# Will this change to a Trainium2 kernel pass its check?

The kernel runs 3 model parts in a row (gptneo, yuan, nllbd) on the 8 cores of one Trainium2 chip. It is written with Tile and Bass and kept as a source tree under src/, which a build step joins into one file. The check builds it, runs it in the instruction-level simulator with the race detector on, and compares the outputs with a reference. The source before the change passes.

## The change

~~~diff
--- a/src/common/arena.py
+++ b/src/common/arena.py
@@ -22,7 +22,9 @@
         ("p0", [128, 128], F32), ("p1", [128, 128], F32), ("pn", [128, 256], BF16), ("pt", [128, 256], BF16),
         ("pd", [128, 8, 256], BF16),
     )),
-    (E, 8192, (("y1_all", [128, 16, 70], F32),)),
+    (E, 8192, (
+        ("all_x1", [128, 8, 70], F32), ("parts_z", [128, 8, 128], BF16), ("all_z", [128, 8, 128], BF16),
+    )),
     (E + 8192, 16384, (("spread", [128, 8, 1024], BF16),)),
     (D, 24576, (("pick", [8, 8, 128], BF16), ("causal", [128, 128], BF16))),
     (E + 8192, 16384, (
@@ -40,20 +42,21 @@
         ("p3", [128, 2, 384], BF16), ("inv3", [128, 2, 128], BF16), ("pt3", [128, 2, 384], BF16),
         ("shift3", [128, 2], F32), ("tot3", [128, 2], F32), ("mixt3", [128, 128], BF16), ("mixtc", [128, 128], BF16),
         ("own_x2", [128, 128], F32), ("msg_x2", [128, 70], F32), ("msg_x3", [128, 70], F32),
-        ("own_x3", [128, 128], F32), ("x_own3", [128, 64], F32), ("hidt3", [128, 512], BF16),
-        ("part3", [128, 8, 128], BF16), ("y2", [128, 128], BF16),
+        ("own_x3", [128, 128], F32), ("hidt3", [128, 512], BF16),
+        ("part3", [128, 8, 128], BF16), ("y2", [128, 128], BF16), ("z", [128, 128], BF16),
     )),
     (E + 24576, END - E - 24576, (
         ("ident", [128, 128], BF16), ("perm", [128, 128], BF16), ("unperm", [128, 128], BF16), ("ones", [1, 128], BF16),
         ("mhalf", [128, 1], F32), ("spare", [128, 1], F32), ("own8", [128, 8], F32),
         ("gb", [128, 32], F32), ("b_down", [1, 256], BF16), ("g_next", [1, 256], BF16), ("g_next32", [128, 2], F32),
         ("stats", [128, 4, 6], F32), ("mv", [128, 2], F32), ("rstd", [128, 1], F32), ("y0", [128, 256], BF16),
-        ("msg0", [128, 129], F32), ("msgs0", [128, 8, 129], F32), ("y0_all", [128, 8, 256], BF16),
-        ("w_o", [128, 16, 256], BF16), ("turns", [1, 192], BF16), ("cos", [128, 128], F32), ("sin", [128, 64], F32),
+        ("msg0", [128, 129], F32), ("msgs0", [128, 8, 129], F32), ("y0_all", [128, 2, 1024], BF16),
+        ("w_o", [128, 2, 2048], BF16), ("turns", [1, 192], BF16), ("cos", [128, 128], F32), ("sin", [128, 64], F32),
         ("ms", [128, 1], F32), ("rs", [128, 1], F32), ("rsq", [128, 1], F32), ("q16", [128, 256], BF16),
         ("v16", [128, 256], BF16), ("s_new", [128, 2], F32), ("p_new", [128, 2], F32), ("shift", [128, 2], F32),
         ("sum", [128, 2], F32), ("tot", [128, 2], F32), ("diag0", [128, 128], BF16), ("diag1", [128, 128], BF16),
-        ("mixt", [128, 256], BF16), ("mixes", [128, 8, 256], BF16), ("y1", [128, 2, 70], F32),
+        ("mixt", [128, 256], BF16), ("part_x", [128, 8, 128], BF16), ("part_z", [128, 8, 128], BF16),
+        ("parts_x", [128, 8, 128], BF16), ("msg_x1", [128, 70], F32),
         ("gb3f", [128, 6, 8], F32), ("own3t", [128, 6], F32), ("up3t", [128, 4], F32), ("kct", [128, 384], BF16),
         ("vc", [128, 384], BF16), ("own3", [6, 128], BF16), ("cols3", [3, 128], BF16), ("up3", [4, 128], BF16),
     )),
--- a/src/common/banks.py
+++ b/src/common/banks.py
@@ -12,11 +12,13 @@
     "qt": (2,),
     "scores": (0, 1),
     "mix": (2,),
-    "y1": (3,),
+    "out": (6, 7, 0, 1),
+    "x": (3,),
     "turn3": (6, 7),
     "proj": (0, 1, 2),
     "scores_own": (3, 0),
     "weights": (6, 7),
+    "z": (4,),
     "mix3": (1,),
     "mem": (6, 7),
     "merge": (4,),
--- a/src/common/exchange.py
+++ b/src/common/exchange.py
@@ -2,6 +2,8 @@
 SENT = 16
 def gather(k, out, src, sem):
     k.pool.remote_dma_broadcast_einops(out, src, k.sem[sem], k.sem["sent"], repeat="R p c -> S p R c")
+def gather_halves(k, out, src, sem):
+    k.pool.remote_dma_broadcast_einops(out, src, k.sem[sem], k.sem["sent"], repeat="R p h c -> S p h R c")
 def gather_rows(k, out, src, sem):
     pattern = "R (j t) c -> S (R j) t c"
     k.pool.remote_dma_broadcast_einops(out, src, k.sem[sem], k.sem["sent"], repeat=pattern, sizes={"t": 8})
--- a/src/common/pe.py
+++ b/src/common/pe.py
@@ -7,7 +7,7 @@
         mm = k.pe.transpose(bank[:, n * 128 : n * 128 + 128], tile, k.at["ident"][:, :])
     return mm
 def warm(k, count):
-    rhs = k.at["w_o"][:, 0:2, :].rearrange("p t n -> p (t n)")
+    rhs = k.at["w_o"][:, 0, 0:512]
     for _ in range(count):
         k.pe.matmul(k.psum["awake"][0][:, :], k.at["ident"][:, :], rhs)
 
--- /dev/null
+++ b/src/common/reduce.py
@@ -0,0 +1,6 @@
+from src.common import exchange, pe
+def total(k, out, extra, unit, parts, arrived):
+    pe.chain(k, out, extra, stop=False)
+    k.pe.wait_ge(k.sem[arrived], exchange.ALL)
+    return pe.chain(k, out, [(unit, parts[:, r, :]) for r in range(8)], start=False)
+
--- a/src/gptneo/config.py
+++ b/src/gptneo/config.py
@@ -1,6 +1,5 @@
 WIDTH, HIDDEN, TOKENS = 2048, 8192, 128
 OWN = HIDDEN // 8
-COLS = WIDTH // 8
 EPS = 1e-05
 X_LOADS = 0
 UP_LOADS = 1
@@ -10,6 +9,5 @@
     "gptneo_w_up": (None, ("core_a", "core_b", "hbm")),
     "gptneo_b_up": (("core_a", "core_b", "hbm"),),
     "gptneo_w_down": (("core_a", "core_b", "hbm"), None),
-    "gptneo_b_down": (("core_a", "core_b", "hbm"),),
 }
 
--- a/src/gptneo/down.py
+++ b/src/gptneo/down.py
@@ -16,9 +16,9 @@
                 mm.then_inc(sem["down_pe"], 1)
     for n in range(4):
         engine, done = ((k.act, sem["down_act"]), (k.dve, sem["down_dve"]))[n % 2]
-        out = at["part"][:, 2 * n : 2 * n + 2, :].rearrange("p a c -> p (a c)")
+        out = at["part"][:, n % 2 * 4 : n % 2 * 4 + 4, n // 2 * 128 : n // 2 * 128 + 128]
         engine.wait_ge(sem["down_pe"], n + 1)
-        evac.copy(k, engine, out, k.psum["down1"][n][:, :]).then_inc(done, 1)
+        evac.copy(k, engine, out, k.psum["down1"][n][:, :].rearrange("p (s c) -> p s c", s=4)).then_inc(done, 1)
     k.pool.wait_ge(sem["down_act"], 2)
     k.pool.wait_ge(sem["down_dve"], 2)
     exchange.scatter(k, at["parts"][:, :, :], at["part"][:, :, :], "got_parts")
--- a/src/gptneo/finish.py
+++ b/src/gptneo/finish.py
@@ -1,14 +1,12 @@
-from src.common import exchange
+from src.common import exchange, reduce
 from src.common.names import ACT, BF16, OP
+from src.gptneo.load import OWN
 def emit(k):
     at, sem = k.at, k.sem
     acc = k.psum["y0"][0][:, 0:256]
-    k.pe.wait_ge(sem["x_own"], 16)
-    k.pe.matmul(acc, at["perm"][:, :], at["x_own"][:, :], start=True, stop=False)
-    k.pe.matmul(acc, at["ones"][:, :], at["b_down"][:, :], start=False, stop=False)
-    k.pe.wait_ge(sem["got_parts"], exchange.ALL)
-    for r in range(8):
-        mm = k.pe.matmul(acc, at["perm"][:, :], at["parts"][:, r, :], start=False, stop=r == 7)
+    k.pe.wait_ge(sem["own"], 16 * OWN)
+    extra = [(at["perm"][:, :], at["x_own"][:, :]), (at["ones"][:, :], at["b_down"][:, :])]
+    mm = reduce.total(k, acc, extra, at["perm"][:, :], at["parts"], "got_parts")
     mm.then_inc(sem["sum_pe"], 1)
     k.dve.wait_ge(sem["sum_pe"], 1)
     k.dve.tensor_copy(at["y0"][:, :], acc).then_inc(sem["sum_dve"], 1)
--- a/src/gptneo/load.py
+++ b/src/gptneo/load.py
@@ -1,6 +1,5 @@
 from concourse import bass
-from src.gptneo import config
-SMALL = 3
+SMALL = 1
 def up(k):
     w = k.ins["gptneo_w_up"][:, :].rearrange("(t p) n -> p t n", p=128)
     out = [(k.at["x"][:, :], k.ins["gptneo_x"][:, :], None)]
@@ -15,13 +14,13 @@
         (k.at["gb_rows"][16:32, :], b.rearrange("(t p) -> t p", p=128)),
     ]
 def small(k):
-    return [
-        (k.at["b_up"][:, :], k.ins["gptneo_b_up"][:].unsqueeze(0)),
-        (k.at["b_down"][:, :], k.ins["gptneo_b_down"][:].unsqueeze(0)),
-        (k.at["g_next"][:, :], k.ins["yuan_g_a"][:].unsqueeze(0)),
-    ]
+    return [(k.at["b_up"][:, :], k.ins["gptneo_b_up"][:].unsqueeze(0))]
+OWN = 6
 def own_columns(k):
     k.core = k.pool.partition_id()
-    cols = bass.ds(k.core * config.COLS, config.COLS)
-    k.pool.dma_start(k.at["x_own"][:, :], k.ins["gptneo_x"][:, cols]).then_inc(k.sem["x_own"], 16)
+    rows = [(n, k.ins[source][:].unsqueeze(0)) for n, source in (("b_down", "gptneo_b_down"), ("g_next", "yuan_g_a"))]
+    for half in range(2):
+        cols, place = bass.ds(k.core * 128 + 1024 * half, 128), slice(128 * half, 128 * half + 128)
+        for n, src in [("x_own", k.ins["gptneo_x"][:, :]), *rows]:
+            k.pool.dma_start(k.at[n][:, place], src[:, cols]).then_inc(k.sem["own"], 16)
 
--- a/src/gptneo/plan.py
+++ b/src/gptneo/plan.py
@@ -1,5 +1,5 @@
 SEMAPHORES = (
-    "rows", "small", "x_own",
+    "rows", "small", "own",
     "n1_dve", "n1_pe", "n1_act",
     "up_pe", "up_act",
     "down_pe", "down_act", "down_dve",
--- a/src/nllbd/finish.py
+++ b/src/nllbd/finish.py
@@ -1,13 +1,11 @@
-from src.common import bias, exchange, pe
+from src.common import bias, exchange, pe, reduce
 from src.common.names import OP
 def emit(k):
     at, sem = k.at, k.sem
     acc = k.psum["y2"][0][:, 0:128]
-    pe.chain(k, acc, [bias.along_columns(k, at["cols3"], 2, slice(0, 128))], stop=False)
+    extra = [bias.along_columns(k, at["cols3"], 2, slice(0, 128))]
     pe.warm(k, 7)
-    k.pe.wait_ge(sem["got_parts3"], exchange.ALL)
-    pairs = [(at["ident"][:, :], at["parts3"][:, r, :]) for r in range(8)]
-    pe.chain(k, acc, pairs, start=False).then_inc(sem["fin_pe"], 1)
+    reduce.total(k, acc, extra, at["ident"][:, :], at["parts3"], "got_parts3").then_inc(sem["fin_pe"], 1)
     k.dve.wait_ge(sem["fin_pe"], 1)
     k.dve.tensor_tensor(at["y2"][:, :], acc, at["own_x3"][:, :], OP.add).then_inc(sem["fin_dve"], 1)
     k.pool.wait_ge(sem["fin_dve"], 1)
--- a/src/nllbd/load.py
+++ b/src/nllbd/load.py
@@ -1,4 +1,3 @@
-from concourse import bass
 from src.nllbd import config
 def small(k):
     vec = lambda n: k.ins[f"nllbd_{n}"][:]
@@ -24,7 +23,4 @@
     up, down = tiles(k, "w_up"), k.ins["nllbd_w_down"][:, :].rearrange("(t p) n -> p t n", p=128)
     loads = out(k, "w_co", ("got_x2", 16)) + [(k.at["w_up3"][:, t : t + 4, :], up[:, t : t + 4, :], None) for t in (0, 4)]
     return loads + [(k.at["w_down3"][:, t : t + 2, :], down[:, t : t + 2, :], None) for t in (0, 2)]
-def own_columns(k):
-    words = k.at["y1_all"][:, :, :].rearrange("p n c -> p (n c)")
-    k.pool.dma_start(k.at["x_own3"][:, :], words[:, bass.ds(k.core * 70, 64)]).then_inc(k.sem["own3"], 16)
 
--- a/src/nllbd/merge.py
+++ b/src/nllbd/merge.py
@@ -6,8 +6,7 @@
     at, sem, acc, i = k.at, k.sem, k.psum["merge"][0][:, 0:128], config.O_LOADS[u]
     pairs = [bias.along_columns(k, at["cols3"], u, slice(0, 128))]
     if u == 0:
-        k.pe.wait_ge(sem["own3"], 16)
-        pairs.append((at["ident"][:, :], at["x_own3"][:, :].bitcast(BF16)))
+        pairs.append((at["ident"][:, :], at["msg_x1"][:, 0:64].bitcast(BF16)))
     pe.chain(k, acc, pairs, stop=False)
     k.pe.wait_ge(sem[f"ring{i % RING}"], LOAD * (i // RING + 1))
     k.pe.wait_ge(sem[arrived], exchange.ALL)
--- a/src/nllbd/plan.py
+++ b/src/nllbd/plan.py
@@ -1,5 +1,5 @@
 SEMAPHORES = (
-    "small3", "own3",
+    "small3",
     "pick", "causal",
     "ln", "ln_pe", "ln_act", "ln_dve",
     "proj_pe", "proj_act", "proj_dve",
@@ -8,13 +8,13 @@
     "merge_pe", "merge",
     "mlp_pe", "mlp_act", "mlp_dve", "fin_pe", "fin_dve",
     "got_mix3", "got_x2", "got_mixc", "got_x3", "got_parts3", "got_y2",
-    "att_done", "att_sent", "y2_here", "mlp_done",
+    "att_done", "att_sent", "z_here", "y2_here", "mlp_done",
 )
 SHARED = "ident", "mhalf", "w_o", "pick", "gb3f", "cols3", "own_x2"
 NORM = "h3", "ht3", "mv3", "rstd3"
 ATTENTION = (
-    "y1_all", "own3t", "causal", "kct", "vc", "w_att", "qkt", "qct", "v3", "p3", "inv3", "pt3", "shift3", "tot3", "mixt3",
-    "mixes3", "x_own3", "msg_x2", "all_x2", "w_o3", "mem", "memt", "w_ck", "w_cv",
+    "all_x1", "msg_x1", "unperm", "part_z", "parts_z", "own3t", "causal", "kct", "vc", "w_att", "qkt", "qct", "v3", "p3", "inv3", "pt3", "shift3", "tot3", "mixt3",
+    "mixes3", "msg_x2", "all_x2", "w_o3", "mem", "memt", "w_ck", "w_cv",
 )
 MLP = (
     "up3t", "mixesc", "own_x3", "msg_x3", "all_x3", "hidt3", "part3", "y2", "parts3",
@@ -26,7 +26,8 @@
     banks = [b[:, :] for b in k.bank]
     return {
         (k.sem["att_done"], 1): whole(k, (*SHARED, *NORM, *ATTENTION)) + banks,
-        (k.sem["att_sent"], 1): whole(k, ("mixtc", "mixesc")),
+        (k.sem["att_sent"], 1): whole(k, ("mixtc", "mixesc", "y0", "z")),
+        (k.sem["z_here"], 1): whole(k, ("all_z",)),
     }
 def mlp_done(k):
     rest = whole(k, (*SHARED, *NORM, *MLP)) + [b[:, :] for b in k.bank]
--- a/src/schedule.py
+++ b/src/schedule.py
@@ -7,7 +7,7 @@
 from src.nllbd import load as nllbd_load
 from src.nllbd import norm as nllbd_norm
 from src.nllbd import vectors as nllbd_vectors
-from src.yuan import keys, output, project, rotate, scores, soft, values, vectors
+from src.yuan import keys, output, partial, project, rotate, scores, soft, values, vectors
 from src.yuan import config as yuan
 from src.yuan import load as yuan_load
 def gptneo_layer(k):
@@ -18,7 +18,7 @@
     stream.feed(k, 0, load.up(k) + load.down(k))
     stream.feed(k, yuan.KEY_LOADS[0], keys_values[:12], ahead=4)
     stream.feed(k, yuan.W_LOADS, w_qk, ahead=4)
-    stream.feed(k, yuan.KEY_LOADS[12], keys_values[12:])
+    stream.feed(k, yuan.KEY_LOADS[12], keys_values[12:] + yuan_load.w_o(k))
     stream.feed(k, nllbd.ATT_LOADS, [load for i in range(3) for load in nllbd_load.projection(k, i)])
     consts.make(k)
     k.act.wait_ge(k.sem["boot"], consts.BOOT)
@@ -44,8 +44,8 @@
     rotate.emit(k)
     bias.make(k)
     consts.causal(k, nllbd.NEG)
-    stream.batch(k, "w_o", yuan_load.w_o(k), k.pool)
-    exchange.gather(k, k.at["y0_all"][:, :, :], k.at["y0"][:, :], "got_y0")
+    halves = k.at["y0_all"][:, :, :].rearrange("p h (r c) -> p h r c", r=8)
+    exchange.gather_halves(k, halves, k.at["y0"][:, :].rearrange("p (h c) -> p h c", h=2), "got_y0")
     first = yuan.EARLY[1]
     for n in range(32):
         if first + n < 32:
@@ -53,13 +53,14 @@
         scores.emit(k, n)
     soft.emit(k)
     values.emit(k)
-    output.emit(k)
+    partial.emit(k)
+    output.hand_over(k)
 def attention(k):
     at, sem = k.at, k.sem
     stream.feed(k, nllbd.ATT_LOADS + 3, nllbd_load.attention(k))
-    nllbd_load.own_columns(k)
     k.pe.wait_ge(sem["causal"], 2)
-    nllbd_norm.emit(k, 0, at["y1_all"], "got_y1")
+    nllbd_norm.emit(k, 0, at["all_x1"], "got_x1")
+    output.scatter_rest(k)
     nllbd_project.own(k)
     k.pe.wait_ge(sem["proj_act"], 2)
     k.pe.wait_ge(sem["proj_dve"], 1)
@@ -68,8 +69,9 @@
         at["mixt3"][:, :], at["mixes3"][:, :, :], "got_mix3",
     )
     memory.turn(k)
-    pe.warm(k, 2)
+    output.rest(k)
     merge.emit(k, 0, at["mixes3"], "got_mix3")
+    output.gather_rest(k)
     memory.keys(k)
     pe.warm(k, 2)
     k.pe.wait_ge(sem["got_x2"], exchange.ALL)
@@ -85,8 +87,11 @@
     )
     pe.warm(k, 8)
     k.dve.nop().then_inc(sem["att_done"], 1)
-    k.pool.wait_ge(sem["sent"], 8 * exchange.SENT)
+    k.pool.wait_ge(sem["sent"], 10 * exchange.SENT)
     k.pool.nop().then_inc(sem["att_sent"], 1)
+    k.act.wait_ge(sem["got_z"], exchange.ALL)
+    k.act.clobber_nop([k.act.lower_ap(at["all_z"][:, :, :])])
+    k.act.nop().then_inc(sem["z_here"], 1)
 def mlp_half(k):
     at, sem = k.at, k.sem
     stream.feed(k, nllbd.O_LOADS[1], nllbd_load.mlp(k))
@@ -100,7 +105,7 @@
     k.sp.wait_ge(sem["got_y2"], exchange.ALL)
     k.sp.clobber_nop([k.sp.lower_ap(at["y2_all"][:, :, :])])
     k.sp.nop().then_inc(sem["y2_here"], 1)
-    k.pool.wait_ge(sem["sent"], 11 * exchange.SENT)
+    k.pool.wait_ge(sem["sent"], 13 * exchange.SENT)
     k.pool.nop().then_inc(sem["mlp_done"], 1)
 def run(k):
     with k.tc.tile_critical(name="gptneo_yuan", no_gpsimd_drain=True):
@@ -108,14 +113,16 @@
         yuan_layer(k)
         pe.warm(k, 10)
         k.pool.wait_ge(k.sem["sent"], 5 * exchange.SENT)
-        for name in ("y0", "y1"):
-            k.sp.wait_ge(k.sem["got_" + name], exchange.ALL)
-            k.sp.clobber_nop([k.sp.lower_ap(k.at[name + "_all"][:, :, :])])
+        for arrived, name in (("got_y0", "y0_all"), ("got_x1", "all_x1")):
+            k.sp.wait_ge(k.sem[arrived], exchange.ALL)
+            k.sp.clobber_nop([k.sp.lower_ap(k.at[name][:, :, :])])
     with k.tc.tile_critical(name="attention", done=plan.attention_done(k)):
         attention(k)
     for f in range(4):
         k.sp.dma_start(k.outs[0][f::4, :], k.flat("y0_all")[32 * f : 32 * f + 32, :])
-    k.sp.dma_start(k.outs[1][:, :].rearrange("p (n c) -> p n c", n=16), k.at["y1_all"][:, :, 0:64].bitcast(BF16))
+    x = k.at["all_x1"][:, :, 0:64].bitcast(BF16)
+    k.sp.dma_start(k.outs[1][:, 0:1024].rearrange("p (r c) -> p r c", r=8), x)
+    k.act.dma_start(k.outs[1][:, 1024:2048], k.flat("all_z"))
     k.tc.no_sync_barrier()
     with k.tc.tile_critical(sync_engine=DVE, name="mlp", done=plan.mlp_done(k)):
         mlp_half(k)
--- a/src/yuan/config.py
+++ b/src/yuan/config.py
@@ -1,20 +1,19 @@
 from src.gptneo.config import END_LOADS
 WIDTH, HEADS, DEPTH, PAST = 2048, 2, 128, 128
-COLS = WIDTH // 8
 EPS, SCALE = 1e-06, 0.088388348
 EARLY = 14, 24
-KEY_LOADS = (*range(END_LOADS, END_LOADS + 12), *range(END_LOADS + 16, END_LOADS + 20))
+KEY_LOADS = (*range(END_LOADS, END_LOADS + 12), *range(END_LOADS + 20, END_LOADS + 24))
 W_LOADS = END_LOADS + 12
-VALUE_LOADS = END_LOADS + 20
-LAST_LOADS = END_LOADS + 36
+VALUE_LOADS = END_LOADS + 24
+O_LOADS = END_LOADS + 40
+LAST_LOADS = END_LOADS + 42
 EIGHT = ("core_a", "core_b", "hbm")
 SHARDS = {
-    "yuan_g_a": (EIGHT,),
     "yuan_w_q": (None, EIGHT),
     "yuan_w_k": (None, EIGHT),
     "yuan_w_v": (None, EIGHT),
     "yuan_k_past": (None, EIGHT, None, None),
     "yuan_v_past": (None, EIGHT, None, None),
-    "yuan_w_o": (None, EIGHT),
+    "yuan_w_o": (EIGHT, None),
 }
 
--- a/src/yuan/load.py
+++ b/src/yuan/load.py
@@ -1,8 +1,9 @@
 def blocks(past):
     return past[:, :, :, :].rearrange("(g f) h (p r) e -> (f h p) g (r e)", f=4, r=8)
 def projection(k, c):
-    src = k.ins["yuan_w_" + "qkv"[c]][:, :].rearrange("(r p i) n -> p r (i n)", p=128, i=2)
-    return [(k.at["w_qkv"][:, c, r : r + 4, :], src[:, r : r + 4, :]) for r in (0, 4)]
+    src = k.ins["yuan_w_" + "qkv"[c]][:, :].rearrange("(a r q i) n -> a q r (i n)", a=2, q=64, i=2)
+    place = k.at["w_qkv"][:, c, :, :]
+    return [(place[64 * a : 64 * a + 64, r : r + 4, :], src[a, :, r : r + 4, :]) for r in (0, 4) for a in (0, 1)]
 def keys(k):
     past, gates = blocks(k.ins["yuan_k_past"]), {0: ("up_pe", 2), 16: ("down_pe", 4)}
     return [(k.at["kv"][:, n : n + 2, :], past[:, n : n + 2, :], gates.get(n)) for n in range(0, 32, 2)]
@@ -13,6 +14,6 @@
     cos, sin = k.ins["yuan_cos"][0:1, :], k.ins["yuan_sin"][0:1, :]
     return [(k.at["turns"][:, 64 * i : 64 * i + 64], src) for i, src in enumerate((cos, cos, sin))]
 def w_o(k):
-    src = k.ins["yuan_w_o"][:, :].rearrange("(t p) n -> p t n", p=128)
-    return [(k.at["w_o"][:, t : t + 4, :], src[:, t : t + 4, :]) for t in (0, 4, 8, 12)]
+    src = k.ins["yuan_w_o"][:, :].rearrange("(h p) n -> p h n", h=2)
+    return [(k.at["w_o"][:, h, :], src[:, h, :], None) for h in range(2)]
 
--- a/src/yuan/output.py
+++ b/src/yuan/output.py
@@ -1,27 +1,28 @@
-from src.common import exchange, pe
-from src.common.names import ACT, BF16
-def emit(k):
-    at, sem = k.at, k.sem
-    k.pool.wait_ge(sem["mix_act"], 1)
-    exchange.gather(k, at["mixes"][:, :, :], at["mixt"][:, :], "got_mix")
-    k.pe.wait_ge(sem["w_o"], 16 * 4)
-    k.pe.wait_ge(sem["qkv_act"], 1)
-    acc = k.psum["y1"][0][:, 0:256]
-    k.pe.matmul(acc, at["unperm"][:, :], at["y0"][:, :], start=True, stop=False)
+from src.common import evac, exchange, pe, reduce
+from src.common.names import BF16
+def hand_over(k):
+    at, sem, acc = k.at, k.sem, k.psum["x"][0][:, 0:128]
     pe.warm(k, 8)
-    k.pe.wait_ge(sem["got_mix"], exchange.ALL)
-    for t in range(16):
-        mm = k.pe.matmul(
-            acc, at["mixes"][:, t // 2, t % 2 * 128 : t % 2 * 128 + 128], at["w_o"][:, t, :], start=False, stop=t == 15
-        )
-    mm.then_inc(sem["o_pe"], 1)
-    k.act.wait_ge(sem["o_pe"], 1)
-    y1 = at["y1"][:, :, 0:64].bitcast(BF16)
-    k.act.activation(y1, acc.rearrange("p (n c) -> p n c", n=2), ACT.Copy).then_inc(sem["o_act"], 1)
-    k.dve.wait_ge(sem["o_act"], 1)
-    for n in range(2):
-        k.dve.bn_stats(at["y1"][:, n, 64:70], y1[:, n, :]).then_inc(sem["o_act"], 1)
-    k.pool.wait_ge(sem["o_act"], 3)
-    flat = [at[name][:, :, :].rearrange("p n c -> p (n c)") for name in ("y1_all", "y1")]
-    exchange.gather(k, flat[0].rearrange("p (r c) -> p r c", r=8), flat[1], "got_y1")
+    extra = [(at["unperm"][:, :], at["y0"][:, 0:128])]
+    reduce.total(k, acc, extra, at["ident"][:, :], at["parts_x"], "got_parts_x").then_inc(sem["x_pe"], 1)
+    x = at["msg_x1"][:, 0:64].bitcast(BF16)
+    k.dve.wait_ge(sem["x_pe"], 1)
+    evac.copy(k, k.dve, x, acc).then_inc(sem["x_dve"], 1)
+    k.dve.wait_ge(sem["x_dve"], 1)
+    k.dve.bn_stats(at["msg_x1"][:, 64:70], x).then_inc(sem["x_dve"], 1)
+    k.pool.wait_ge(sem["x_dve"], 2)
+    exchange.gather(k, at["all_x1"][:, :, :], at["msg_x1"][:, :], "got_x1")
+def scatter_rest(k):
+    k.pool.wait_ge(k.sem["o_act"], 2)
+    k.pool.wait_ge(k.sem["o_dve"], 2)
+    exchange.scatter(k, k.at["parts_z"][:, :, :], k.at["part_z"][:, :, :], "got_parts_z")
+def rest(k):
+    at, sem, acc = k.at, k.sem, k.psum["z"][0][:, 0:128]
+    extra = [(at["unperm"][:, :], at["y0"][:, 128:256])]
+    reduce.total(k, acc, extra, at["ident"][:, :], at["parts_z"], "got_parts_z").then_inc(sem["z_pe"], 1)
+    k.act.wait_ge(sem["z_pe"], 1)
+    evac.copy(k, k.act, at["z"][:, :], acc).then_inc(sem["z_act"], 1)
+def gather_rest(k):
+    k.pool.wait_ge(k.sem["z_act"], 1)
+    exchange.gather(k, k.at["all_z"][:, :, :], k.at["z"][:, :], "got_z")
 
--- /dev/null
+++ b/src/yuan/partial.py
@@ -0,0 +1,22 @@
+from src.common import evac, exchange
+from src.common.names import LOAD, RING
+from src.yuan import config
+def emit(k):
+    at, sem = k.at, k.sem
+    for i in (config.O_LOADS, config.O_LOADS + 1):
+        k.pe.wait_ge(sem[f"ring{i % RING}"], LOAD * (i // RING + 1))
+    k.pe.wait_ge(sem["mix_act"], 1)
+    for n, bank in enumerate(k.psum["out"]):
+        for h in range(2):
+            mix, w = at["mixt"][:, h * 128 : h * 128 + 128], at["w_o"][:, h, n * 512 : n * 512 + 512]
+            mm = k.pe.matmul(bank[:, :], mix, w, start=h == 0, stop=h == 1)
+        mm.then_inc(sem["o_pe"], 1)
+    for n, bank in enumerate(k.psum["out"]):
+        engine, done = ((k.act, sem["o_act"]), (k.dve, sem["o_dve"]))[n % 2]
+        out = k.flat(("part_x", "part_z")[n // 2])[:, n % 2 * 512 : n % 2 * 512 + 512]
+        engine.wait_ge(sem["o_pe"], n + 1)
+        evac.copy(k, engine, out, bank[:, :]).then_inc(done, 1)
+    k.pool.wait_ge(sem["o_act"], 1)
+    k.pool.wait_ge(sem["o_dve"], 1)
+    exchange.scatter(k, at["parts_x"][:, :, :], at["part_x"][:, :, :], "got_parts_x")
+
--- a/src/yuan/plan.py
+++ b/src/yuan/plan.py
@@ -1,10 +1,11 @@
 SEMAPHORES = (
-    "cos", "w_v", "w_o",
+    "cos", "w_v",
     "kt_pe", "kt_act", "kt_dve",
     "rms", "qkv_pe", "qkv_act",
     "rot_dve", "qt_pe",
     "sc_pe", "soft_dve", "soft_act",
-    "pv_pe", "mix_act", "o_pe", "o_act",
-    "got_mix", "got_y1",
+    "pv_pe", "mix_act",
+    "o_pe", "o_act", "o_dve", "x_pe", "x_dve", "z_pe", "z_act",
+    "got_parts_x", "got_x1", "got_parts_z", "got_z",
 )
 
--- a/src/yuan/project.py
+++ b/src/yuan/project.py
@@ -17,11 +17,11 @@
     for t in range(16):
         xt = at["msgs0"][:, t // 2, t % 2 * 64 : t % 2 * 64 + 64].bitcast(BF16)
         for c in range(3):
-            i = config.W_LOADS + 2 * c + t // 8
             if t % 8 == 0 and c == 2:
-                k.pe.wait_ge(sem["w_v"], 16 * 2)
+                k.pe.wait_ge(sem["w_v"], 16 * 4)
             elif t % 8 == 0:
-                k.pe.wait_ge(sem[f"ring{i % RING}"], LOAD * (i // RING + 1))
+                for i in range(config.W_LOADS + 4 * c + t // 4, config.W_LOADS + 4 * c + t // 4 + 2):
+                    k.pe.wait_ge(sem[f"ring{i % RING}"], LOAD * (i // RING + 1))
             w = at["w_qkv"][:, c, t // 2, t % 2 * 256 : t % 2 * 256 + 256]
             mm = k.pe.matmul(k.psum["qkv"][c][:, 0:256], xt, w, start=t == 0, stop=t == 15)
             if t == 15:
--- a/src/yuan/vectors.py
+++ b/src/yuan/vectors.py
@@ -1,8 +1,8 @@
 from src.common import vectors
-from src.gptneo.load import SMALL
+from src.gptneo.load import OWN
 def emit(k):
     at, sem = k.at, k.sem
-    k.pe.wait_ge(sem["small"], 16 * SMALL)
+    k.pe.wait_ge(sem["own"], 16 * OWN)
     k.pe.wait_ge(sem["cos"], 48)
     k.pe.wait_ge(sem["down_act"], 2)
     vectors.spread(k, k.psum["turns"][0][:, 0:192], at["turns"][:, :])
~~~

## Review

The change moves tiles in src/common/arena.py and splits the output exchange. Which offsets and sizes does the arena give each tile, and which tiles share the bytes at E, where all_x1, parts_z and all_z are to lie?

~~~text
$ cat -n src/common/arena.py | sed -n '1,80p'
1	from math import prod
2	from src.common.names import BF16, F32
3	BASE, END = 16512, 229344
4	A = BASE
5	B = A + 65536
6	D = B + 65536
7	E = D + 24576
8	LANES = (
9	    (A, 65536, (("w_up", [128, 16, 1024], BF16), ("w_down", [128, 8, 2048], BF16))),
10	    (B, 2048, (("gb3", [6, 1024], BF16),)),
11	    (B + 32768, 1024, (("gb_rows", [32, 128], BF16), ("x_own", [128, 256], BF16))),
12	    (B + 40960, 24576, (
13	        ("x", [128, 2048], BF16), ("h", [128, 2048], BF16), ("ht", [128, 16, 128], BF16), ("hidt", [128, 8, 128], BF16),
14	        ("part", [128, 8, 256], BF16), ("parts", [128, 8, 256], BF16), ("b_up", [1, 1024], BF16),
15	    )),
16	    (B + 40960, 512, (("y0sq", [128, 256], BF16),)),
17	    (A, 65536, (("kv", [128, 32, 1024], BF16),)),
18	    (B, 65536, (("kt", [128, 32, 1024], BF16),)),
19	    (D, 24576, (("w_qkv", [128, 3, 8, 512], BF16),)),
20	    (E, 8192, tuple((f"turn{i}", [128, 256], F32) for i in (1, 2, 3, 4))),
21	    (E, 8192, (
22	        ("p0", [128, 128], F32), ("p1", [128, 128], F32), ("pn", [128, 256], BF16), ("pt", [128, 256], BF16),
23	        ("pd", [128, 8, 256], BF16),
24	    )),
25	    (E, 8192, (("y1_all", [128, 16, 70], F32),)),
26	    (E + 8192, 16384, (("spread", [128, 8, 1024], BF16),)),
27	    (D, 24576, (("pick", [8, 8, 128], BF16), ("causal", [128, 128], BF16))),
28	    (E + 8192, 16384, (
29	        ("mixes3", [128, 8, 128], BF16), ("mixesc", [128, 8, 128], BF16), ("parts3", [128, 8, 128], BF16),
30	        ("all_x2", [128, 8, 70], F32), ("all_x3", [128, 8, 70], F32), ("y2_all", [128, 8, 128], BF16),
31	    )),
32	    (B, 65536, (
33	        ("w_att", [128, 4, 8, 128], BF16), ("w_o3", [128, 8, 128], BF16), ("w_co3", [128, 8, 128], BF16),
34	        ("w_up3", [128, 8, 512], BF16), ("w_down3", [128, 4, 1024], BF16),
35	    )),
36	    (A, 65536, (
37	        ("mem", [128, 3, 1024], BF16), ("memt", [128, 8, 384], BF16), ("w_ck", [128, 8, 128], BF16),
38	        ("w_cv", [128, 8, 128], BF16), ("h3", [128, 1024], BF16), ("ht3", [128, 8, 128], BF16), ("mv3", [128, 2], F32),
39	        ("rstd3", [128, 1], F32), ("qkt", [128, 256], BF16), ("qct", [128, 128], BF16), ("v3", [128, 128], BF16),
40	        ("p3", [128, 2, 384], BF16), ("inv3", [128, 2, 128], BF16), ("pt3", [128, 2, 384], BF16),
41	        ("shift3", [128, 2], F32), ("tot3", [128, 2], F32), ("mixt3", [128, 128], BF16), ("mixtc", [128, 128], BF16),
42	        ("own_x2", [128, 128], F32), ("msg_x2", [128, 70], F32), ("msg_x3", [128, 70], F32),
43	        ("own_x3", [128, 128], F32), ("x_own3", [128, 64], F32), ("hidt3", [128, 512], BF16),
44	        ("part3", [128, 8, 128], BF16), ("y2", [128, 128], BF16),
45	    )),
46	    (E + 24576, END - E - 24576, (
47	        ("ident", [128, 128], BF16), ("perm", [128, 128], BF16), ("unperm", [128, 128], BF16), ("ones", [1, 128], BF16),
48	        ("mhalf", [128, 1], F32), ("spare", [128, 1], F32), ("own8", [128, 8], F32),
49	        ("gb", [128, 32], F32), ("b_down", [1, 256], BF16), ("g_next", [1, 256], BF16), ("g_next32", [128, 2], F32),
50	        ("stats", [128, 4, 6], F32), ("mv", [128, 2], F32), ("rstd", [128, 1], F32), ("y0", [128, 256], BF16),
51	        ("msg0", [128, 129], F32), ("msgs0", [128, 8, 129], F32), ("y0_all", [128, 8, 256], BF16),
52	        ("w_o", [128, 16, 256], BF16), ("turns", [1, 192], BF16), ("cos", [128, 128], F32), ("sin", [128, 64], F32),
53	        ("ms", [128, 1], F32), ("rs", [128, 1], F32), ("rsq", [128, 1], F32), ("q16", [128, 256], BF16),
54	        ("v16", [128, 256], BF16), ("s_new", [128, 2], F32), ("p_new", [128, 2], F32), ("shift", [128, 2], F32),
55	        ("sum", [128, 2], F32), ("tot", [128, 2], F32), ("diag0", [128, 128], BF16), ("diag1", [128, 128], BF16),
56	        ("mixt", [128, 256], BF16), ("mixes", [128, 8, 256], BF16), ("y1", [128, 2, 70], F32),
57	        ("gb3f", [128, 6, 8], F32), ("own3t", [128, 6], F32), ("up3t", [128, 4], F32), ("kct", [128, 384], BF16),
58	        ("vc", [128, 384], BF16), ("own3", [6, 128], BF16), ("cols3", [3, 128], BF16), ("up3", [4, 128], BF16),
59	    )),
60	)
61	def spots():
62	    out = {}
63	    for base, room, tensors in LANES:
64	        at = base
65	        for name, shape, dtype in tensors:
66	            out[name] = (at, shape, dtype)
67	            at += -(-prod(shape[1:]) * (4 if dtype == F32 else 2) // 32) * 32
68	        assert at <= base + room, (tensors[0][0], at - base, room)
69	    return out
70	def place(nc, name, offset, shape, dtype):
71	    return nc.alloc_sbuf_tensor_at(name, shape, dtype, offset=offset)
~~~

The arena lines place all_x1, parts_z and all_z over turn1 to turn4 and over p0, p1, pn, pt and pd, and w_o keeps 8192 bytes. The change lists z and merge both in bank 4. Which other names of src/common/banks.py hold banks 0, 1, 3, 4, 6 and 7?

~~~text
$ cat -n src/common/banks.py | sed -n '1,50p'
1	PLAN = {
2	    "gain1": (4,),
3	    "turn1": (0, 1, 2, 3),
4	    "hid1": (4, 5),
5	    "down1": (0, 1, 2, 3),
6	    "turns": (2,),
7	    "columns": (3,),
8	    "y0": (0,),
9	    "y0t": (1,),
10	    "keys": (4, 5, 6, 7),
11	    "qkv": (3, 0, 1),
12	    "qt": (2,),
13	    "scores": (0, 1),
14	    "mix": (2,),
15	    "y1": (3,),
16	    "turn3": (6, 7),
17	    "proj": (0, 1, 2),
18	    "scores_own": (3, 0),
19	    "weights": (6, 7),
20	    "mix3": (1,),
21	    "mem": (6, 7),
22	    "merge": (4,),
23	    "mem_keys": (2,),
24	    "mem_values": (0,),
25	    "scores_mem": (3, 2),
26	    "hid3": (0, 1),
27	    "down3": (2, 3),
28	    "y2": (6,),
29	    "awake": (5,),
30	}
~~~

The lines show merge in bank 4 and awake in bank 5, but not how PLAN becomes memory. Open hazards: merge may overwrite bank 4 before z_act, warm may read w_o during its load, ring counts. Does merge.emit place any PE wait before its first matmul into bank 4?

~~~text
$ cat -n src/nllbd/merge.py | sed -n '1,45p'
1	from src.common import bias, exchange, pe
2	from src.common.names import ACT, BF16, LOAD, OP, RING
3	from src.nllbd import config
4	STEPS = 3
5	def emit(k, u, mixes, arrived):
6	    at, sem, acc, i = k.at, k.sem, k.psum["merge"][0][:, 0:128], config.O_LOADS[u]
7	    pairs = [bias.along_columns(k, at["cols3"], u, slice(0, 128))]
8	    if u == 0:
9	        k.pe.wait_ge(sem["own3"], 16)
10	        pairs.append((at["ident"][:, :], at["x_own3"][:, :].bitcast(BF16)))
11	    pe.chain(k, acc, pairs, stop=False)
12	    k.pe.wait_ge(sem[f"ring{i % RING}"], LOAD * (i // RING + 1))
13	    k.pe.wait_ge(sem[arrived], exchange.ALL)
14	    w = at[("w_o3", "w_co3")[u]]
15	    pe.chain(k, acc, [(mixes[:, r, :], w[:, r, :]) for r in range(8)], start=False).then_inc(sem["merge_pe"], 1)
16	    kept, msg, done = at[f"own_x{u + 2}"], at[f"msg_x{u + 2}"], STEPS * u
17	    k.dve.wait_ge(sem["merge_pe"], u + 1)
18	    if u == 0:
19	        k.dve.tensor_copy(kept[:, :], acc).then_inc(sem["merge"], 1)
20	    else:
21	        k.dve.tensor_tensor(kept[:, :], acc, at["own_x2"][:, :], OP.add).then_inc(sem["merge"], 1)
22	    k.dve.wait_ge(sem["merge"], done + 1)
23	    k.dve.bn_stats(msg[:, 64:70], kept[:, :]).then_inc(sem["merge"], 1)
24	    k.act.wait_ge(sem["merge"], done + 1)
25	    k.act.activation(msg[:, 0:64].bitcast(BF16), kept[:, :], ACT.Copy).then_inc(sem["merge"], 1)
26	    k.pool.wait_ge(sem["merge"], done + 3)
27	    exchange.gather(k, at[f"all_x{u + 2}"][:, :, :], msg[:, :], f"got_x{u + 2}")
~~~

No PE wait precedes the chain of line 11 once the own3 wait of line 9 goes; lines 12 and 13 come after it. In src/schedule.py, what stands around pe.warm at the place of rest, and which feeds and batches set the order of loads that the ring counts and w_o depend on?

~~~text
$ cat -n src/schedule.py | sed -n '10,89p'
10	from src.yuan import keys, output, project, rotate, scores, soft, values, vectors
11	from src.yuan import config as yuan
12	from src.yuan import load as yuan_load
13	def gptneo_layer(k):
14	    stream.batch(k, "rows", load.rows(k), k.act)
15	    stream.batch(k, "small", load.small(k), k.act)
16	    keys_values = yuan_load.keys(k) + yuan_load.values(k)
17	    w_qk = [(*pair, None) for c in range(2) for pair in yuan_load.projection(k, c)]
18	    stream.feed(k, 0, load.up(k) + load.down(k))
19	    stream.feed(k, yuan.KEY_LOADS[0], keys_values[:12], ahead=4)
20	    stream.feed(k, yuan.W_LOADS, w_qk, ahead=4)
21	    stream.feed(k, yuan.KEY_LOADS[12], keys_values[12:])
22	    stream.feed(k, nllbd.ATT_LOADS, [load for i in range(3) for load in nllbd_load.projection(k, i)])
23	    consts.make(k)
24	    k.act.wait_ge(k.sem["boot"], consts.BOOT)
25	    consts.table(k, ACT.Gelu_apprx_tanh)
26	    norm.emit(k)
27	    stream.batch(k, "cos", yuan_load.small(k), k.pool)
28	    stream.batch(k, "small3", nllbd_load.small(k), k.pool)
29	    load.own_columns(k)
30	    consts.later(k)
31	    up.emit(k)
32	    consts.table(k, ACT.Exp)
33	    down.emit(k)
34	    stream.batch(k, "w_v", yuan_load.projection(k, 2), k.act)
35	    vectors.emit(k)
36	    nllbd_vectors.emit(k)
37	    for n in range(yuan.EARLY[0]):
38	        keys.emit(k, n)
39	    finish.emit(k)
40	    for n in range(yuan.EARLY[0], yuan.EARLY[1]):
41	        keys.emit(k, n)
42	def yuan_layer(k):
43	    project.emit(k)
44	    rotate.emit(k)
45	    bias.make(k)
46	    consts.causal(k, nllbd.NEG)
47	    stream.batch(k, "w_o", yuan_load.w_o(k), k.pool)
48	    exchange.gather(k, k.at["y0_all"][:, :, :], k.at["y0"][:, :], "got_y0")
49	    first = yuan.EARLY[1]
50	    for n in range(32):
51	        if first + n < 32:
52	            keys.emit(k, first + n)
53	        scores.emit(k, n)
54	    soft.emit(k)
55	    values.emit(k)
56	    output.emit(k)
57	def attention(k):
58	    at, sem = k.at, k.sem
59	    stream.feed(k, nllbd.ATT_LOADS + 3, nllbd_load.attention(k))
60	    nllbd_load.own_columns(k)
61	    k.pe.wait_ge(sem["causal"], 2)
62	    nllbd_norm.emit(k, 0, at["y1_all"], "got_y1")
63	    nllbd_project.own(k)
64	    k.pe.wait_ge(sem["proj_act"], 2)
65	    k.pe.wait_ge(sem["proj_dve"], 1)
66	    attend.emit(
67	        k, 0, at["qkt"][:, 0:128], at["qkt"][:, 128:256], [at["v3"]], nllbd_vectors.own(k, "b_v"),
68	        at["mixt3"][:, :], at["mixes3"][:, :, :], "got_mix3",
69	    )
70	    memory.turn(k)
71	    pe.warm(k, 2)
72	    merge.emit(k, 0, at["mixes3"], "got_mix3")
73	    memory.keys(k)
74	    pe.warm(k, 2)
75	    k.pe.wait_ge(sem["got_x2"], exchange.ALL)
76	    memory.values(k)
77	    nllbd_norm.emit(k, 1, at["all_x2"], "got_x2")
78	    nllbd_project.cross(k)
79	    k.pe.wait_ge(sem["proj_act"], 3)
80	    k.pe.wait_ge(sem["mem_act"], 4)
81	    vc = [at["vc"][:, j * 128 : j * 128 + 128] for j in range(3)]
82	    attend.emit(
83	        k, 1, at["qct"][:, :], at["kct"][:, :], vc, nllbd_vectors.own(k, "b_cv"), at["mixtc"][:, :], at["mixesc"][:, :, :],
84	        "got_mixc",
85	    )
86	    pe.warm(k, 8)
87	    k.dve.nop().then_inc(sem["att_done"], 1)
88	    k.pool.wait_ge(sem["sent"], 8 * exchange.SENT)
89	    k.pool.nop().then_inc(sem["att_sent"], 1)
~~~

What does src/common/ do between PLAN and k.psum, do pe.chain and pe.warm contain a wait, and where does stream order loads?

~~~text
$ grep -rnE 'psum|PLAN|def |wait_ge|w_o|RING|start=|LOAD|memset' src/common
src/common/bias.py:1:def make(k):
src/common/bias.py:2:    k.pool.wait_ge(k.sem["qkv_pe"], 3)
src/common/bias.py:6:def along_columns(k, rows, i, cols):
src/common/bias.py:9:def along_partitions(k, rows, i, cols):
src/common/kit.py:4:    def __init__(self, tc, ins, outs):
src/common/kit.py:10:        self.bank = [tc.nc.alloc_psum_tensor(f"bank{i}", [128, 512], names.F32) for i in range(8)]
src/common/kit.py:11:        self.psum = {n: [self.bank[i] for i in numbers] for n, numbers in banks.PLAN.items()}
src/common/kit.py:14:    def bf16(self, name, i=0):
src/common/kit.py:15:        return self.psum[name][i][:, :].bitcast(names.BF16)
src/common/kit.py:16:    def flat(self, name):
src/common/arena.py:33:        ("w_att", [128, 4, 8, 128], BF16), ("w_o3", [128, 8, 128], BF16), ("w_co3", [128, 8, 128], BF16),
src/common/arena.py:52:        ("w_o", [128, 16, 256], BF16), ("turns", [1, 192], BF16), ("cos", [128, 128], F32), ("sin", [128, 64], F32),
src/common/arena.py:61:def spots():
src/common/arena.py:70:def place(nc, name, offset, shape, dtype):
src/common/banks.py:1:PLAN = {
src/common/semaphores.py:1:from src.common.names import RING
src/common/semaphores.py:6:    *(f"ring{i}" for i in range(RING)),
src/common/stream.py:1:from src.common.names import LOAD, RING
src/common/stream.py:2:def feed(k, first, loads, ahead=6):
src/common/stream.py:5:            k.sp.wait_ge(k.sem[gate[0]], gate[1])
src/common/stream.py:7:            k.sp.wait_ge(k.sem[f"ring{(i - ahead) % RING}"], LOAD * ((i - ahead) // RING + 1))
src/common/stream.py:8:        k.sp.dma_start(dst, src).then_inc(k.sem[f"ring{i % RING}"], LOAD)
src/common/stream.py:9:def batch(k, sem, loads, engine):
src/common/names.py:5:RING, LOAD = 8, 16
src/common/evac.py:2:def copy(k, engine, out, tile):
src/common/evac.py:4:def affine(k, engine, out, tile, gain, bias):
src/common/evac.py:8:def plus(k, engine, out, tile, bias):
src/common/evac.py:12:def relu(k, engine, out, tile, bias):
src/common/consts.py:3:def make(k):
src/common/consts.py:5:    k.pool.memset(at["ident"][:, :], 1.0).then_inc(boot, 1)
src/common/consts.py:6:    k.pool.wait_ge(boot, 1)
src/common/consts.py:11:    k.pool.memset(at["mhalf"][:, :], -0.5).then_inc(boot, 1)
src/common/consts.py:12:    k.pool.memset(at["ones"][:, :], 1.0).then_inc(boot, 1)
src/common/consts.py:13:    k.pool.wait_ge(boot, 4)
src/common/consts.py:17:def later(k):
src/common/consts.py:19:    k.dve.memset(at["spread"][:, :, :], 0.0).then_inc(k.sem["spread"], 1)
src/common/consts.py:20:    k.dve.wait_ge(k.sem["boot"], BOOT)
src/common/consts.py:24:def causal(k, neg):
src/common/consts.py:26:    k.pool.memset(mask[:, :], 0.0).then_inc(k.sem["causal"], 1)
src/common/consts.py:27:    k.pool.wait_ge(k.sem["causal"], 1)
(64 lines in all)
~~~

kit.py lines 10 and 11 answer that names sharing a bank number share memory, and the grep, cut at 40 lines, did not reach src/common/pe.py; the schedule shows only pe.warm between memory.turn and merge.emit. Does pe.chain or pe.warm hold a wait that would order the merge writes after the act copy of z?

~~~text
$ cat -n src/common/pe.py | sed -n '1,30p'
1	def chain(k, out, pairs, start=True, stop=True, **how):
2	    for n, (lhst, rhs) in enumerate(pairs):
3	        mm = k.pe.matmul(out, lhst, rhs, start=start and n == 0, stop=stop and n == len(pairs) - 1, **how)
4	    return mm
5	def transposes(k, bank, tiles):
6	    for n, tile in enumerate(tiles):
7	        mm = k.pe.transpose(bank[:, n * 128 : n * 128 + 128], tile, k.at["ident"][:, :])
8	    return mm
9	def warm(k, count):
10	    rhs = k.at["w_o"][:, 0:2, :].rearrange("p t n -> p (t n)")
11	    for _ in range(count):
12	        k.pe.matmul(k.psum["awake"][0][:, :], k.at["ident"][:, :], rhs)
~~~

pe.chain and pe.warm hold no wait, so the bank 4 race stands on the PE side. Still open are warm reading w_o during its load, and the renumbered ring loads. Where over src/ is warm called, and how are LAST_LOADS, ATT_LOADS and O_LOADS defined?

~~~text
$ grep -rnE 'warm\(|_LOADS =|_LOADS, |LAST_LOADS|bf16\("turn3|\"merge\"|psum\["(proj|scores_own|mix3|mem)"' src
src/gptneo/config.py:5:X_LOADS = 0
src/gptneo/config.py:6:UP_LOADS = 1
src/gptneo/config.py:7:DOWN_LOADS = 9
src/gptneo/config.py:8:END_LOADS = 17
src/nllbd/norm.py:13:    pe.warm(k, (7, 0, 7)[u])
src/nllbd/norm.py:17:        pe.transposes(k, k.bf16("turn3", part), tiles).then_inc(sem["ln_pe"], 1)
src/nllbd/norm.py:22:        tile = k.bf16("turn3", t // 4)[:, t % 4 * 128 : t % 4 * 128 + 128]
src/nllbd/config.py:1:from src.yuan.config import LAST_LOADS
src/nllbd/config.py:5:ATT_LOADS = LAST_LOADS
src/nllbd/config.py:6:MEM_LOADS = LAST_LOADS + 4
src/nllbd/config.py:7:O_LOADS = LAST_LOADS + 7, LAST_LOADS + 8
src/nllbd/config.py:8:UP_LOADS = LAST_LOADS + 9
src/nllbd/config.py:9:DOWN_LOADS = LAST_LOADS + 11
src/nllbd/mlp.py:6:    for i in range(config.UP_LOADS, config.UP_LOADS + 2):
src/nllbd/mlp.py:25:    for i in range(config.DOWN_LOADS, config.DOWN_LOADS + 2):
src/nllbd/project.py:6:    for i in range(config.ATT_LOADS, config.ATT_LOADS + 3):
src/nllbd/project.py:12:            mm = k.pe.matmul(k.psum["proj"][c][:, 0:128], lhst, rhs, start=n == 0, stop=n == 7)
src/nllbd/project.py:15:    q, kt, v = (bank[:, 0:128] for bank in k.psum["proj"])
src/nllbd/project.py:27:        mm = k.pe.matmul(k.psum["proj"][0][:, 0:128], at["w_att"][:, 3, t, :], at["ht3"][:, t, :], start=n == 0, stop=n == 7)
src/nllbd/project.py:30:    q = k.psum["proj"][0][:, 0:128]
src/nllbd/merge.py:6:    at, sem, acc, i = k.at, k.sem, k.psum["merge"][0][:, 0:128], config.O_LOADS[u]
src/nllbd/merge.py:19:        k.dve.tensor_copy(kept[:, :], acc).then_inc(sem["merge"], 1)
src/nllbd/merge.py:21:        k.dve.tensor_tensor(kept[:, :], acc, at["own_x2"][:, :], OP.add).then_inc(sem["merge"], 1)
src/nllbd/merge.py:22:    k.dve.wait_ge(sem["merge"], done + 1)
src/nllbd/merge.py:23:    k.dve.bn_stats(msg[:, 64:70], kept[:, :]).then_inc(sem["merge"], 1)
src/nllbd/merge.py:24:    k.act.wait_ge(sem["merge"], done + 1)
src/nllbd/merge.py:25:    k.act.activation(msg[:, 0:64].bitcast(BF16), kept[:, :], ACT.Copy).then_inc(sem["merge"], 1)
src/nllbd/merge.py:26:    k.pool.wait_ge(sem["merge"], done + 3)
src/nllbd/plan.py:8:    "merge_pe", "merge",
src/nllbd/memory.py:6:    for i in range(config.MEM_LOADS, config.MEM_LOADS + 3):
src/nllbd/finish.py:7:    pe.warm(k, 7)
src/nllbd/attend.py:12:    pe.warm(k, 3 + u)
src/nllbd/attend.py:40:        pe.chain(k, k.psum["mix3"][0][64 * h : 64 * h + 64, 0:128], pairs, tile_position=(0, 64 * h)).then_inc(sem["at_pe"], 1)
src/nllbd/attend.py:42:    evac.plus(k, k.dve, mixt, k.psum["mix3"][0][:, 0:128], bias).then_inc(d, 1)
src/schedule.py:20:    stream.feed(k, yuan.W_LOADS, w_qk, ahead=4)
src/schedule.py:22:    stream.feed(k, nllbd.ATT_LOADS, [load for i in range(3) for load in nllbd_load.projection(k, i)])
src/schedule.py:71:    pe.warm(k, 2)
src/schedule.py:74:    pe.warm(k, 2)
src/schedule.py:86:    pe.warm(k, 8)
src/schedule.py:94:    pe.warm(k, 8)
(48 lines in all)
~~~

ATT_LOADS equals LAST_LOADS, so attention loads follow w_o in number, but the list was cut at 40 of 48 lines, so warm calls are not all shown. In src/common/stream.py, which earlier load does feed wait for, across two feeds too?

~~~text
$ cat -n src/common/stream.py | sed -n '1,20p'
1	from src.common.names import LOAD, RING
2	def feed(k, first, loads, ahead=6):
3	    for i, (dst, src, gate) in enumerate(loads, first):
4	        if gate:
5	            k.sp.wait_ge(k.sem[gate[0]], gate[1])
6	        if i >= ahead:
7	            k.sp.wait_ge(k.sem[f"ring{(i - ahead) % RING}"], LOAD * ((i - ahead) // RING + 1))
8	        k.sp.dma_start(dst, src).then_inc(k.sem[f"ring{i % RING}"], LOAD)
9	def batch(k, sem, loads, engine):
10	    for dst, src in loads:
11	        engine.dma_start(dst, src).then_inc(k.sem[sem], 16)
~~~

Line 7 of feed waits for load i-6, or i-4 where ahead is 4, for i at least ahead and across feeds; where ahead drops from 6 to 4, at load 17, it skips loads 11 and 12. Do lines in src/yuan call pe.warm or read w_o earlier than partial.emit?

~~~text
$ grep -rnE 'warm|w_o|"(mix|scores|qt|qkv)"\]|"(pv_pe|mix_act|soft_act|soft_dve|qkv_act|sc_pe)"' src/yuan
src/yuan/soft.py:6:    at, sem, d, a = k.at, k.sem, k.sem["soft_dve"], k.sem["soft_act"]
src/yuan/soft.py:8:    scores = [bank[:, 0:128] for bank in k.psum["scores"]]
src/yuan/soft.py:11:        k.dve.wait_ge(sem["sc_pe"], h + 1)
src/yuan/config.py:18:    "yuan_w_o": (None, EIGHT),
src/yuan/output.py:5:    k.pool.wait_ge(sem["mix_act"], 1)
src/yuan/output.py:7:    k.pe.wait_ge(sem["w_o"], 16 * 4)
src/yuan/output.py:8:    k.pe.wait_ge(sem["qkv_act"], 1)
src/yuan/output.py:11:    pe.warm(k, 8)
src/yuan/output.py:15:            acc, at["mixes"][:, t // 2, t % 2 * 128 : t % 2 * 128 + 128], at["w_o"][:, t, :], start=False, stop=t == 15
src/yuan/values.py:6:    mix = k.psum["mix"][0][:, 0:256].rearrange("p (h g f) -> p g f h", h=2, f=4)
src/yuan/values.py:7:    k.pe.wait_ge(sem["soft_dve"], soft.EXPANDED)
src/yuan/values.py:17:    k.pe.wait_ge(sem["qkv_act"], 1)
src/yuan/values.py:18:    k.pe.wait_ge(sem["soft_dve"], soft.DIAGONAL)
src/yuan/values.py:21:            k.psum["mix"][0][:, h * 128 : h * 128 + 128], at["v16"][:, h * 128 : h * 128 + 128], at[f"diag{h}"][:, :],
src/yuan/values.py:24:    mm.then_inc(sem["pv_pe"], 1)
src/yuan/values.py:25:    k.act.wait_ge(sem["pv_pe"], 1)
src/yuan/values.py:26:    evac.copy(k, k.act, at["mixt"][:, :], k.psum["mix"][0][:, 0:256]).then_inc(sem["mix_act"], 1)
src/yuan/project.py:26:            mm = k.pe.matmul(k.psum["qkv"][c][:, 0:256], xt, w, start=t == 0, stop=t == 15)
src/yuan/project.py:31:    k.act.activation(at["v16"][:, :], k.psum["qkv"][2][:, 0:256], ACT.Copy, scale=at["rs"][:, :]).then_inc(sem["qkv_act"], 1)
src/yuan/plan.py:2:    "cos", "w_v", "w_o",
src/yuan/plan.py:4:    "rms", "qkv_pe", "qkv_act",
src/yuan/plan.py:6:    "sc_pe", "soft_dve", "soft_act",
src/yuan/plan.py:7:    "pv_pe", "mix_act", "o_pe", "o_act",
src/yuan/scores.py:6:        k.pe.wait_ge(sem["qkv_act"], 1)
src/yuan/scores.py:12:                k.psum["scores"][h][32 * f : 32 * f + 32, 0:128],
src/yuan/scores.py:17:            mm.then_inc(sem["sc_pe"], 1)
src/yuan/rotate.py:22:    products(k, k.psum["qkv"][0], at["rsq"][:, 0:1], at["turn1"][:, :].rearrange("p (h e) -> p h e", h=2), split("turn2"))
src/yuan/rotate.py:31:    products(k, k.psum["qkv"][1], at["rs"][:, 0:1], at["turn3"][:, :].rearrange("p (h e) -> p h e", h=2), split("turn4"))
src/yuan/load.py:15:def w_o(k):
src/yuan/load.py:16:    src = k.ins["yuan_w_o"][:, :].rearrange("(t p) n -> p t n", p=128)
src/yuan/load.py:17:    return [(k.at["w_o"][:, t : t + 4, :], src[:, t : t + 4, :]) for t in (0, 4, 8, 12)]
~~~

In src/yuan the printed warm call is output.py line 11, after line 7's w_o wait; partial.emit waits on rings for loads 57 and 58 before hand_over warms. What in lib/concourse says how the race detector treats PSUM and reports an unordered read and write?

~~~text
$ grep -rnE '[Rr]ace[ _]?(detect|condition|checker)|detect_race|RaceDetect|data race|pending.zero|accumulation group' lib/concourse
(library or docs, not printed)
~~~

The grep pointed to race_detector.pyi line 112 and to bass.py line 1412, where detection is on by default, and showed no rule for PSUM. Open: norm on the eight-block all_x1, and banks 0 and 1 reused after partial. In src/nllbd/norm.py, which blocks are read, and which engine waits stand before PE goes on?

~~~text
$ cat -n src/nllbd/norm.py | sed -n '1,40p'
1	from src.common import evac, exchange, norms, pe
2	from src.common.names import BF16
3	from src.nllbd import config
4	CHAIN = 5
5	ORDER = 0, 4, 1, 5, 2, 6, 3, 7
6	def emit(k, u, rows, arrived):
7	    at, sem, done = k.at, k.sem, CHAIN * u
8	    k.dve.wait_ge(sem[arrived], exchange.ALL)
9	    k.dve.bn_aggr(at["mv3"][:, :], rows[:, 0:8, 64:70]).then_inc(sem["ln"], 1)
10	    norms.rstd(k, at["rstd3"][:, :], at["mv3"][:, 1:2], config.EPS, sem["ln"], done + 1)
11	    pieces = [rows[:, 4 * n : 4 * n + 4, 0:64].bitcast(BF16) for n in range(2)]
12	    norms.centre(k, at["h3"], pieces, at["mv3"], at["rstd3"][:, 0:1], sem["ln"], done + 3)
13	    pe.warm(k, (7, 0, 7)[u])
14	    k.pe.wait_ge(sem["ln"], done + 5)
15	    for part in range(2):
16	        tiles = [at["h3"][:, t::8] for t in range(4 * part, 4 * part + 4)]
17	        pe.transposes(k, k.bf16("turn3", part), tiles).then_inc(sem["ln_pe"], 1)
18	    for t in range(8):
19	        engine, ready = ((k.act, sem["ln_act"]), (k.dve, sem["ln_dve"]))[t // 4]
20	        if t % 4 == 0:
21	            engine.wait_ge(sem["ln_pe"], 2 * u + t // 4 + 1)
22	        tile = k.bf16("turn3", t // 4)[:, t % 4 * 128 : t % 4 * 128 + 128]
23	        gain, bias = at["gb3f"][:, 2 * u, t : t + 1], at["gb3f"][:, 2 * u + 1, t : t + 1]
24	        evac.affine(k, engine, at["ht3"][:, t, :], tile, gain, bias).then_inc(ready, 1)
25	def wait_tile(k, u, t):
26	    k.pe.wait_ge(k.sem["ln_act" if t < 4 else "ln_dve"], 4 * u + t % 4 + 1)
~~~

norm reads eight blocks through line 11, and act and dve feed ht3 on lines 18 to 24 after their earlier evacuations, while wait_tile holds PE. Does race_detector.pyi say that accesses to PSUM are checked, so that the unordered z copy and merge write in bank 4 would be reported?

~~~text
$ grep -rnE 'PSUM|psum|raise|race|order|access' lib/concourse/race_detector.pyi
(library or docs, not printed)
~~~

race_detector.pyi lines 34 to 48 showed that PSUM is tracked and that two engines in one bank and partition quadrant without order are reported, reads included. The bank 4 hazard should therefore fire. What does the check print for the changed kernel?

## Verdict

1. The change splits the Yuan output. rest sums the second half in PSUM z and act copies it after z_pe. merge.emit follows rest directly; gather_rest comes later.
2. The change puts z in bank 4; banks.py line 22 has merge there too. kit.py lines 10 and 11 make both names the same tensor, and both use columns 0:128.
3. Before, nothing else read bank 4 at this point: the schedule had pe.warm on line 71, and awake is bank 5.
4. Now PE increments z_pe and goes straight into merge.py line 11. The change removes the own3 wait of line 9; pe.chain (pe.py lines 1 to 4) has no wait, and lines 12 and 13 of merge.py come after it. z_act is awaited by pool, in gather_rest. Nothing orders the act read of bank 4 before the first PE write of merge. race_detector.pyi lines 34 to 48 cover PSUM, reads included. This should fire.
5. Ring counts: the loads stay contiguous, though stream.py line 7 skips loads 11 and 12, as before the change; w_o gets 57 and 58, ATT_LOADS starts at 59.
6. Warm against the w_o load: partial.emit waits for both loads before hand_over warms; not every warm call was printed, so it remains slightly open.
7. Banks 0 and 1: act and dve evacuate them before the norm.py evacuations that wait_tile guards; whether project.py calls wait_tile was not read. attend.py and memory.py are also largely unread.
8. The heaviest risk is step 4: data race.

Forecast: data race.

## The check

~~~text
tile_stack_gptneo_yuan_nllbd.py: 47 modules, 1214 lines
E   concourse.bass_interp.WorkerRaceCondition: Worker process crashed during simulation: 5 (exit code 1), 6 (exit code 1)
E   Worker 5 raised bass_rust.PsumBankConflict: PSUM bank conflict (core 4): Activation READ(bank4) and the earlier PE WRITE(bank4) both use PSUM bank 4, partitions 0-31, and nothing orders them: the earlier instruction is PE instruction #1149 and engine Activation is only synchronized with PE instructions through #1148. Two engines may not access one 2048-byte PSUM bank within the same 32-partition quadrant at the same time, reads included and whether or not their bytes overlap (here partitions 0-127 on PE and 0-127 on Activation): the bank is one single-ported RAM per partition and the hardware does not arbitrate. On trn2 the NEFF runs to completion and NRT reports TRAINIUM_NC_ERROR_TYPE_PSUM_COLLISION (NRT_EXEC_COMPLETED_WITH_ERR, code 1004), a colliding read can return corrupted data and a colliding Activation or DVE write is mostly dropped; measured for every pairing of a PE write, an Activation read or write and a DVE read or write in one block, clean across quadrants and across banks. Order the two with a semaphore wait, or put them on different banks. (neuron-cc's scheduler f
E   Prior Instruction I-2098 :  PE Matmult out=[dt.float32@bank4_set:[[512, 128], [1, 128]]] in=[dt.bfloat16@timed_kernel/cols3_207_set:[[128, 3], [1, 128]], dt.bfloat16@timed_kernel/pick_123_set:[[1024, 3], [1, 128]]] start_tensor_calc=True stop_tensor_calc=False tile_size=(32, 128) tile_position=(0, 0)  layer=timed_kernel
E   Current Instruction I-2097 : ACT Activation wait:S[z_pe]>=1 out=[dt.bfloat16@timed_kernel/z_161_set:[[128, 128], [1, 128]]] in=[dt.float32@bank4_set:[[512, 128], [1, 128]], 0, 1, 0] func=ActivationFunctionType.Copy  update:S[z_act]++1 layer=timed_kernel
E   Prior WRITE AP: PhysicalAccessPattern(ap=[[512, 128], [1, 128]], offset=0, dtype=dt.float32, dynamic_ap_info=None, memref='bank4', memsetref='bank4_set', shape_register=None, bass_ap=None)
E   Current READ AP: PhysicalAccessPattern(ap=[[512, 128], [1, 128]], offset=0, dtype=dt.float32, dynamic_ap_info=None, memref='bank4', memsetref='bank4_set', shape_register=None, bass_ap=None)
E   Prior Instruction Traceback:
E     File "test_sim_stack_gptneo_yuan_nllbd.py", line 1161, in test_tile_stack_gptneo_yuan_nllbd
E       _rtest()
E     File "test_sim_stack_gptneo_yuan_nllbd.py", line 867, in test_tile_stack_gptneo_yuan_nllbd
E       _ret = tile_stack_gptneo_yuan_nllbd_kernel(tc, ins, outs)
E     File "src/main.py:13, in tile_stack_gptneo_yuan_nllbd_kernel
E       schedule__run(k)
E     File "src/schedule.py:120, in schedule__run
E       schedule__attention(k)
E     File "src/schedule.py:73, in schedule__attention
E       nllbd_merge__emit(k, 0, at["mixes3"], "got_mix3")
E     File "src/nllbd/merge.py:10, in nllbd_merge__emit
E       common_pe__chain(k, acc, pairs, stop=False)
E     File "src/common/pe.py:3, in common_pe__chain
E       mm = k.pe.matmul(out, lhst, rhs, start=start and n == 0, stop=stop and n == len(pairs) - 1, **how)
E   Current Instruction Traceback:
E     File "test_sim_stack_gptneo_yuan_nllbd.py", line 1161, in test_tile_stack_gptneo_yuan_nllbd
E       _rtest()
E     File "test_sim_stack_gptneo_yuan_nllbd.py", line 867, in test_tile_stack_gptneo_yuan_nllbd
E       _ret = tile_stack_gptneo_yuan_nllbd_kernel(tc, ins, outs)
E     File "src/main.py:13, in tile_stack_gptneo_yuan_nllbd_kernel
E       schedule__run(k)
E     File "src/schedule.py:120, in schedule__run
E       schedule__attention(k)
E     File "src/schedule.py:72, in schedule__attention
E       yuan_output__rest(k)
E     File "src/yuan/output.py:24, in yuan_output__rest
E       common_evac__copy(k, k.act, at["z"][:, :], acc).then_inc(sem["z_act"], 1)
E     File "src/common/evac.py:3, in common_evac__copy
E       return engine.activation(out, tile, common_names__ACT.Copy) if engine is k.act else engine.tensor_copy(out, tile)
E   (The other workers' errors are in this exception's `raised`, and on stderr.)
1 failed
~~~

## Finding the cause

The check reports a PSUM bank conflict in bank 4: the act copy at output.py line 24 against the first merge matmul at merge.py line 10. A separate bank would keep the overlap. In src/nllbd/attend.py, which banks are used, and does PE wait for their readers before attend ends?

~~~text
$ cat -n src/nllbd/attend.py | sed -n '1,50p'
1	from src.common import evac, exchange, pe, softmax
2	def emit(k, u, qt, kt, values, bias, mixt, mixes, arrived):
3	    at, sem, keys = k.at, k.sem, kt.shape[1]
4	    d, a, p0, d0, a0 = sem["at_dve"], sem["at_act"], 6 * u, 8 * u, 3 * u
5	    banks = k.psum["scores_mem" if u else "scores_own"]
6	    for h in range(2):
7	        rows, out = slice(64 * h, 64 * h + 64), banks[h][:, 0:keys]
8	        mm = pe.chain(k, out, [(qt[rows, :], kt[rows, :])], stop=u == 1, tile_position=(64 * h, 0))
9	        if u == 0:
10	            mm = pe.chain(k, out, [(at["ident"][:, :], at["causal"][:, :])], start=False)
11	        mm.then_inc(sem["at_pe"], 1)
12	    pe.warm(k, 3 + u)
13	    for h in range(2):
14	        shift, tot, scores = at["shift3"][:, h : h + 1], at["tot3"][:, h : h + 1], banks[h][:, 0:keys]
15	        k.dve.wait_ge(sem["at_pe"], p0 + h + 1)
16	        softmax.shift(k, shift, scores, d)
17	        k.act.wait_ge(d, d0 + h + 1)
18	        softmax.exp(k, at["p3"][:, h, 0:keys], scores, shift, tot, a)
19	    for h in range(2):
20	        tot = at["tot3"][:, h : h + 1]
21	        k.dve.wait_ge(a, a0 + h + 1)
22	        softmax.inverse(k, tot, d)
23	        k.dve.wait_ge(d, d0 + 2 * h + 3)
24	        softmax.diagonal(k, at["inv3"][:, h, :], at["ident"][:, :], tot, d)
25	        k.pe.wait_ge(d, d0 + 2 * h + 4)
26	        for j in range(keys // 128):
27	            tile = k.psum["weights"][h][:, j * 128 : j * 128 + 128]
28	            mm = k.pe.matmul(tile, at["p3"][:, h, j * 128 : j * 128 + 128], at["inv3"][:, h, :])
29	        mm.then_inc(sem["at_pe"], 1)
30	    k.act.wait_ge(sem["at_pe"], p0 + 3)
31	    evac.copy(k, k.act, at["pt3"][:, 0, 0:keys], k.psum["weights"][0][:, 0:keys]).then_inc(a, 1)
32	    k.dve.wait_ge(sem["at_pe"], p0 + 4)
33	    evac.copy(k, k.dve, at["pt3"][:, 1, 0:keys], k.psum["weights"][1][:, 0:keys]).then_inc(d, 1)
34	    for h in range(2):
35	        if h == 0:
36	            k.pe.wait_ge(a, a0 + 3)
37	        else:
38	            k.pe.wait_ge(d, d0 + 7)
39	        pairs = [(v[:, 64 * h : 64 * h + 64], at["pt3"][:, h, j * 128 : j * 128 + 128]) for j, v in enumerate(values)]
40	        pe.chain(k, k.psum["mix3"][0][64 * h : 64 * h + 64, 0:128], pairs, tile_position=(0, 64 * h)).then_inc(sem["at_pe"], 1)
41	    k.dve.wait_ge(sem["at_pe"], p0 + 6)
42	    evac.plus(k, k.dve, mixt, k.psum["mix3"][0][:, 0:128], bias).then_inc(d, 1)
43	    k.pool.wait_ge(d, d0 + 8)
44	    exchange.gather_rows(k, mixes, mixt, arrived)
~~~

Bank 3 holds head 0 of scores_own; its dve and act readers precede the counts that PE awaits on line 25, so PE leaves attend with it free, and scores_mem is the later user. In src/nllbd/memory.py, which banks do turn, keys and values use, and what orders them after act?

~~~text
$ cat -n src/nllbd/memory.py | sed -n '1,50p'
1	from src.common import evac, pe
2	from src.common.names import LOAD, RING
3	from src.nllbd import config, vectors
4	def turn(k):
5	    at, sem = k.at, k.sem
6	    for i in range(config.MEM_LOADS, config.MEM_LOADS + 3):
7	        k.pe.wait_ge(sem[f"ring{i % RING}"], LOAD * (i // RING + 1))
8	    for a in range(3):
9	        if a == 2:
10	            k.pe.wait_ge(sem["mem_act"], 1)
11	        pe.transposes(k, k.bf16("mem", a % 2), [at["mem"][:, a, t::8] for t in range(8)]).then_inc(sem["mem_pe"], 1)
12	        out = at["memt"][:, :, a * 128 : a * 128 + 128]
13	        tile = k.bf16("mem", a % 2).rearrange("p (t n) -> p t n", t=8)
14	        engine, done = ((k.act, sem["mem_act"]), (k.dve, sem["mem_dve"]))[a % 2]
15	        engine.wait_ge(sem["mem_pe"], a + 1)
16	        evac.copy(k, engine, out, tile).then_inc(done, 1)
17	def keys(k):
18	    at, sem, bank = k.at, k.sem, k.psum["mem_keys"][0][:, 0:384]
19	    k.pe.wait_ge(sem["mem_act"], 2)
20	    k.pe.wait_ge(sem["mem_dve"], 1)
21	    pe.chain(k, bank, [(at["w_ck"][:, t, :], at["memt"][:, t, :]) for t in range(8)]).then_inc(sem["mem_pe"], 1)
22	    k.act.wait_ge(sem["mem_pe"], 4)
23	    evac.plus(k, k.act, at["kct"][:, :], bank, vectors.own(k, "b_ck")).then_inc(sem["mem_act"], 1)
24	def values(k):
25	    at, sem, bank = k.at, k.sem, k.psum["mem_values"][0]
26	    for a in range(3):
27	        pairs = [(at["memt"][:, t, a * 128 : a * 128 + 128], at["w_cv"][:, t, :]) for t in range(8)]
28	        mm = pe.chain(k, bank[:, a * 128 : a * 128 + 128], pairs)
29	    mm.then_inc(sem["mem_pe"], 1)
30	    k.act.wait_ge(sem["mem_pe"], 5)
31	    evac.copy(k, k.act, at["vc"][:, :], bank[:, 0:384]).then_inc(sem["mem_act"], 1)
~~~

memory.py showed turn in banks 6 and 7 through bf16, keys in bank 2 and values in bank 0; schedule.py line 80 makes PE wait for the fourth mem_act before scores_mem. Does the check pass with z in bank 3?

The message names act reading bank 4 (output.py line 24, after z_pe) while PE instruction 1149, the first merge matmul from merge.py line 10, writes the same bank. The change put z in bank 4 beside merge and emits merge.emit right after output.rest. PE increments z_pe with its last z matmul and starts the merge chain at once, because the waits of merge.emit come later and the removed own3 wait would not have concerned z_act. In this place z_act is awaited by pool in gather_rest. Nothing therefore keeps the merge write behind the z copy. Bank 3 is free there: the score readers of head 0 finish before PE leaves attend, and scores_mem follows the fourth mem_act increment, which act makes after the z copy.

~~~diff
--- a/src/common/banks.py
+++ b/src/common/banks.py
@@ -18,7 +18,7 @@
     "proj": (0, 1, 2),
     "scores_own": (3, 0),
     "weights": (6, 7),
-    "z": (4,),
+    "z": (3,),
     "mix3": (1,),
     "mem": (6, 7),
     "merge": (4,),
~~~

The check likely passes. The bank 4 conflict should go away, and bank 3 is ordered on both sides: by the PE wait on at_dve in attend before z, and by the wait for the fourth mem_act before scores_mem. The merge matmuls still start without waiting for the z copy.

~~~text
tile_stack_gptneo_yuan_nllbd.py: 47 modules, 1214 lines
Relative error of output 0 in the simulator: 2.730e-03
Relative error of output 1 in the simulator: 4.044e-03
Relative error of output 2 in the simulator: 6.658e-03
1 passed
~~~

## Why

The change placed z in PSUM bank 4, where merge already lay, and src/schedule.py emits merge.emit directly after output.rest. PE increments z_pe with its last z matmul, and merge.py's first chain then starts without waiting for z_act, which pool awaits in gather_rest. The act copy in output.py line 24 and the first matmul of that chain therefore met in bank 4 unordered. The check reported PsumBankConflict with exactly these two instructions. Changing only z's entry in src/common/banks.py to bank 3 made the check pass, which isolates the shared bank as the cause. In these runs, a PE write into bank 4 that nothing ordered behind act's copy from it failed, while the same copy from bank 3, where the next PE chain, scores_mem, stands behind PE's wait for the fourth mem_act increment, held.

Read before the verdict: src/common/arena.py:1-80, src/common/banks.py:1-50, src/nllbd/merge.py:1-45, src/schedule.py:10-89, src/common/pe.py:1-30, src/common/stream.py:1-20, src/nllbd/norm.py:1-40.
